# Will this change to a Trainium2 kernel pass its check?

The kernel runs 3 model parts in a row (falcon, hunyuan, whisper) on the 8 cores of one Trainium2 chip. It is written with Tile and Bass and kept as a source tree under src/, which a build step joins into one file. The check builds it, runs it in the instruction-level simulator with the race detector on, and compares the outputs with a reference. The source before the change passes.

## The change

~~~diff
--- a/src/common/handover.py
+++ b/src/common/handover.py
@@ -25,7 +25,7 @@
             n = min(width, self.cols - c0)
             if n > 0:
                 src = rows[64 * h:64 * h + SHARE * n_tiles, :n]
-                tokens_to_all(self.batch, self.x[c][:, :, c0:c0 + n], src)
+                tokens_to_all(self.batch, self.x[c][:, :, c0:c0 + n], src, counted=True)
                 self.sent.append(slice(c0, c0 + n))
                 self.layer.nc.vector.tensor_copy(self.own[at:at + SHARE * n_tiles, c0:c0 + n], src)
     def finish(self, c):
--- a/src/common/norms.py
+++ b/src/common/norms.py
@@ -29,14 +29,14 @@
     for bank, on_act, ks in groups:
         for i, k in enumerate(ks):
             scale_shift(L.nc, out(k), bank[:, i, :], scale(k), shift(k), on_act)
-def rms_heads(L, z, out, squares, sums, engine=None, meanwhile=None):
+def head_roots(L, z, squares, sums):
     nc, (rows, heads, width) = L.nc, z.shape
     sums = sums.next()[0:rows, 0:heads]
     for i in range(heads):
         nc.scalar.activation(squares.next()[0:rows, :], z[:, i, :], ACT.Square, accum_out=sums[:, i:i + 1])
     rsqrt(nc, sums, sums, L.eps, 1.0 / width)
-    if meanwhile is not None:
-        meanwhile()
-    (engine or nc.gpsimd).tensor_tensor(out, z, repeated(sums, width), ALU.mult)
+    return sums
+def scale_heads(engine, out, z, roots):
+    engine.tensor_tensor(out, z, repeated(roots, z.shape[2]), ALU.mult)
     return out
 
--- a/src/common/ownership.py
+++ b/src/common/ownership.py
@@ -8,6 +8,6 @@
     send(L, out, in_, alone, rearrange="R (S j) t f -> S (t j) R f", sizes={"j": SHARE, "t": in_.shape[1]})
 def tokens_to_columns(L, out, in_):
     send(L, out, in_, rearrange="R (t j) (S n) -> S (R j) t n", sizes={"j": SHARE, "n": out.shape[2]})
-def tokens_to_all(batch, out, in_):
-    batch.send(out, in_, repeat="R (t a) f -> S (R a) t f", sizes={"t": out.shape[1]})
+def tokens_to_all(batch, out, in_, counted=False):
+    batch.send(out, in_, counted, repeat="R (t a) f -> S (R a) t f", sizes={"t": out.shape[1]})
 
--- a/src/falcon/mlp.py
+++ b/src/falcon/mlp.py
@@ -100,16 +100,15 @@
     end = len(blocks) - 1
     batch_ends = (2, end) if last else (end,)
     L.hand_over.reserve(c, len(batch_ends))
-    L.exchange.open([b.parts for b in blocks] + [b.rows for b in blocks], 2 * len(blocks), counted=True)
+    L.exchange.open([b.parts for b in blocks] + [b.rows for b in blocks], len(blocks) + len(store_after), counted=True)
     def pass_on(n):
-        rows, cols = blocks[n].rows, blocks[n].cols
-        slot = lambda r: rows[:, r, cols]
-        L.hand_over.send(c, slot(0), blocks[n].lo, blocks[n].width)
+        L.hand_over.send(c, blocks[n].rows[:, 0, blocks[n].cols], blocks[n].lo, blocks[n].width)
         if n in batch_ends:
             L.hand_over.finish(c)
-        stored = store_after.get(n)
-        store = (lambda: store_rows(L, stored[0], c, stored[1])) if stored else None
-        to_rank_0(L, slot, slot(0), [rows[:, 1:, cols]], store, in_place=True)
+    def collect(n):
+        rows, lo = store_after[n]
+        slot = lambda r: rows[:, r, :]
+        to_rank_0(L, slot, slot(0), [rows[:, 1:, :]], lambda: store_rows(L, rows, c, lo), in_place=True)
     def compute(n):
         send_partials(L, blocks[n], down_block(L, blocks[n]))
     def finish(n, on_pe=False):
@@ -118,8 +117,9 @@
         guest, enter = L.fill.emit, L.arena.enter
         run_steps(
             (compute, 0), (guest,), (compute, 1), (guest,), (finish, 0), (pass_on, 0), (compute, 2), (guest,), (finish, 1),
-            (compute, 3), (pass_on, 1), (guest,), (compute, 4), (enter, "f_end"),
+            (pass_on, 1), (compute, 3), (guest,), (compute, 4), (enter, "f_end"),
             (guest,), (finish, 2, True), (pass_on, 2), (guest,), (finish, 3, True), (pass_on, 3), (finish, 4, True), (pass_on, 4),
+            (collect, 1), (collect, 2), (collect, 4),
         )
         L.fill.drain()
     else:
@@ -128,6 +128,9 @@
             finish(n)
             if n:
                 pass_on(n - 1)
+            if n - 1 in store_after:
+                collect(n - 1)
         pass_on(end)
+        collect(end)
     L.exchange.close()
 
--- a/src/hunyuan/cross.py
+++ b/src/hunyuan/cross.py
@@ -2,7 +2,7 @@
 from src.common.elementwise import add, mul, repeated
 from src.common.exchange import send
 from src.common.matmul import accumulate, contract, turn, turn_blocks
-from src.common.norms import rms_heads, rsqrt
+from src.common.norms import head_roots, rsqrt, scale_heads
 from src.common.ordering import scoped
 from src.common.softmax import divide_by_sum, negated_max
 from src.common.types import ACT, BF16, F32
@@ -23,7 +23,8 @@
     contract(nc, bank[:], [(L.memT[:, k, 128 * i:128 * i + 128], L.wckv[:, :, k, :]) for k in range(8)])
     add(nc, z[:], bank[:].rearrange("p a (h e) -> p (a h) e", e=E), L.bckv[:].rearrange("p (a e) -> p a e", e=E))
     nc.gpsimd.tensor_copy(L.vc[:, i, :, 0:E], z[:, 2:4, :])
-    L.kn[i] = rms_heads(L, z[:, 0:2, :], L.zn.next()[:, 0:2, :], L.squares, L.square_sums)
+    roots = head_roots(L, z[:, 0:2, :], L.squares, L.square_sums)
+    L.kn[i] = scale_heads(nc.gpsimd, L.zn.next()[:, 0:2, :], z[:, 0:2, :], roots)
 @scoped
 def text_gain(L):
     nc = L.nc
--- a/src/hunyuan/layer.py
+++ b/src/hunyuan/layer.py
@@ -27,7 +27,7 @@
     L.m01, L.part01, L.mod01 = L.keep("m01", [128, 8, 22]), L.keep("part01", [128, 22]), L.keep("mod01", [128, 22])
     L.m2, L.part2 = L.keep("m2", [128, 8, 11]), L.keep("part2", [128, 11])
     L.exchange.reserve([L.m01])
-    first_section(L)
+    first_section(L, behind=x.tile(0)[:, 0:1])
     alloc_qkv_phase(L)
     alloc_heads(L)
     for unit in (begin_mod01, mod01, first_rows, finish_mod01, first_tiles, more_tiles):
@@ -75,10 +75,10 @@
     nc.gpsimd.memset(L.vc[:, :, :, E:E + 1], 1.0)
     nc.gpsimd.memset(L.kc[64:128, :, :], 0.0)
     run_steps(
-        (qkv_norm, L, 0), (qkv_matmul, L, 1), (qk_turn, L, 0), (qkv_norm, L, 1), (qkv_matmul, L, 2), (ln_moments, L, 1, 0, 3),
-        (qk_turn, L, 1), (qkv_norm, L, 2), (qkv_matmul, L, 3), (qk_turn, L, 2), (ln_moments, L, 1, 3), (ln_roots, L, 1),
-        (ln_apply, L, 4), (ln_apply, L, 5), (qkv_norm, L, 3), (mod2, L), (turn_tiles, L, 4, 5), (qkv_matmul, L, 4), (qk_turn, L, 3),
-        (qkv_norm, L, 4), (qkv_matmul, L, 5), (qkv_norm, L, 5), (early_max, L, 1), (qk_turn, L, 4), (qk_turn, L, 5),
+        (qkv_norm, L, 0), (qkv_matmul, L, 1), (qkv_norm, L, 1), (qk_turn, L, 0), (qkv_matmul, L, 2), (qkv_norm, L, 2), (qk_turn, L, 1),
+        (ln_moments, L, 1, 0, 3), (qkv_matmul, L, 3), (qkv_norm, L, 3), (qk_turn, L, 2), (ln_moments, L, 1, 3), (ln_roots, L, 1),
+        (early_max, L, 0), (ln_apply, L, 4), (ln_apply, L, 5), (mod2, L), (qk_turn, L, 3), (turn_tiles, L, 4, 5), (qkv_matmul, L, 4),
+        (qkv_norm, L, 4), (qkv_matmul, L, 5), (qkv_norm, L, 5), (qk_turn, L, 4), (early_max, L, 1), (qk_turn, L, 5),
     )
     self_attention(L, lambda: keep_warm(L, 3, "pv"), lambda: text_turn(L))
 def output(L):
--- a/src/hunyuan/plan.py
+++ b/src/hunyuan/plan.py
@@ -48,13 +48,13 @@
 def head_vectors(L):
     L.head_rows = Rows(L.heads, L.keep("head_rows", [20, E], BF16), tuple(HEAD_COLUMNS), E)
     return [L.head_rows.load(L.ins)]
-def first_section(L):
+def first_section(L, behind):
     L.wm01, m01 = w_mod(L, 0, 2 * D, "w_mod01", pieces=2)
     L.wm2, m2 = w_mod(L, 2 * D, D, "w_mod2")
     w_q, w_k, w_v = w_qkv(L)
     L.stream.section("hunyuan_first", [
-        cond_row(L), [w_q, w_v], m01, [*mod01_bias(L), *head_vectors(L)], m2, [w_k, *qkv_bias(L)],
-    ])
+        cond_row(L), m01, [w_q, w_v], [*mod01_bias(L), *head_vectors(L)], m2, [w_k, *qkv_bias(L)],
+    ], behind=behind)
 def text_section(L):
     L.stream.section("hunyuan_text", [text(L), late_vectors(L)])
 def load_o(L):
--- a/src/hunyuan/qkv.py
+++ b/src/hunyuan/qkv.py
@@ -1,17 +1,16 @@
 from src.common.arena import BankRing, Ring, Shelf
 from src.common.elementwise import add
 from src.common.matmul import accumulate, contract, turn_blocks
-from src.common.norms import normalise, rms_heads, rsqrt, scale_groups, turn_groups
+from src.common.norms import head_roots, normalise, rsqrt, scale_groups, scale_heads, turn_groups
 from src.common.ordering import scoped
 from src.common.types import ACT, BF16, F32, P
-from src.hunyuan.attn import early_max
 from src.hunyuan.config import D, E, KT, NT, SL, T
 GROUPS = (
     (range(0, 4), [(D // 4 * i, D // 4 * (i + 1)) for i in range(4)]),
     (range(4, 6), [(0, 512), (1024, D), (512, 768), (768, 1024)]),
 )
 def alloc_qkv_phase(L):
-    L.xn, L.acc, L.qn = {}, {}, {}
+    L.xn, L.acc, L.qk_z, L.qk_roots = {}, {}, {}, {}
     L.ln_stats = [L.keep("ln_stats", [P, len(tts), 27]) for tts, _ in GROUPS]
     L.st = {tt: stats[:, i, :] for stats, (tts, _) in zip(L.ln_stats, GROUPS) for i, tt in enumerate(tts)}
     L.xh = Ring(L, "xh", [P, D], BF16, 4)
@@ -68,16 +67,17 @@
         contract(nc, v[:], [(h, L.wqkv[2][:, k, :])], opens=k == 0, closes=k == KT - 1)
 @scoped
 def qkv_norm(L, tt):
-    nc, (qk, v), z = L.nc, L.acc[tt], L.z.next()
+    nc, (qk, v) = L.nc, L.acc[tt]
+    z = L.qk_z[tt] = L.z.next()
     by_head = lambda ap: ap.rearrange("p (a e) -> p a e", e=E)
     add(nc, z[:], qk[:].rearrange("p a (h e) -> p (a h) e", e=E), by_head(L.bqkv[:, 0:2 * SL]))
     add(nc, L.V[:, tt, :, 0:E], by_head(v[:]), by_head(L.bqkv[:, 2 * SL:3 * SL]))
-    last = {"engine": nc.vector, "meanwhile": lambda: early_max(L, 0)} if tt == NT - 1 else {}
-    L.qn[tt] = rms_heads(L, z[:], L.zn.next()[:], L.squares, L.square_sums, **last)
+    L.qk_roots[tt] = head_roots(L, z[:], L.squares, L.square_sums)
 @scoped
 def qk_turn(L, tt):
-    nc, bank = L.nc, L.turn_banks.next()
-    turn_blocks(L, bank[0:E], [L.qn[tt][:, i, :] for i in range(4)])
+    nc, bank, zn = L.nc, L.turn_banks.next(), L.zn.next()
+    scale_heads(nc.vector, zn[:], L.qk_z[tt][:], L.qk_roots[tt])
+    turn_blocks(L, bank[0:E], [zn[:, i, :] for i in range(4)])
     cols = slice(P * tt, P * tt + P)
     nc.scalar.copy(L.qT[0:E, :, cols], bank[0:E, 0:2, :])
     nc.scalar.activation(L.kT[0:E, :, cols], bank[0:E, 2:4, :], ACT.Copy, scale=L.gk[:, 0:1])
~~~

## Review

The diff moves the head scaling from qkv_norm into qk_turn, so L.z tiles and the roots in L.square_sums now live from one step to a later one. Where are the rings L.z, L.zn, L.squares and L.square_sums built, with how many slots, and which lines in src/ take from them or call early_max?

~~~text
$ grep -rnE 'L\.z\b|L\.zn\b|square_sums|L\.squares|early_max|qk_z|"zn?"|\.qn\b' src
src/hunyuan/cross.py:22:    nc, bank, z = L.nc, L.bank("text_kv", [128, 2, SL], F32, i), L.z.next()
src/hunyuan/cross.py:26:    L.kn[i] = rms_heads(L, z[:, 0:2, :], L.zn.next()[:, 0:2, :], L.squares, L.square_sums)
src/hunyuan/layer.py:9:from src.hunyuan.attn import alloc_attention, early_max, self_attention
src/hunyuan/layer.py:81:        (qkv_norm, L, 4), (qkv_matmul, L, 5), (qkv_norm, L, 5), (early_max, L, 1), (qk_turn, L, 4), (qk_turn, L, 5),
src/hunyuan/attn.py:53:def early_max(L, n):
src/hunyuan/attn.py:55:        maxima(L, n, 0, i, L.bank("early_max", [P, NB], F32, (n, i)))
src/hunyuan/qkv.py:7:from src.hunyuan.attn import early_max
src/hunyuan/qkv.py:14:    L.xn, L.acc, L.qn = {}, {}, {}
src/hunyuan/qkv.py:18:    L.z = Ring(L, "z", [P, 4, E], F32, 3)
src/hunyuan/qkv.py:19:    L.zn = Ring(L, "zn", [P, 4, E], BF16, 4)
src/hunyuan/qkv.py:20:    L.squares = L.kept.ring("squares", [P, E], BF16, 2)
src/hunyuan/qkv.py:21:    L.square_sums = L.kept.ring("square_sums", [P, 4], F32, 4)
src/hunyuan/qkv.py:71:    nc, (qk, v), z = L.nc, L.acc[tt], L.z.next()
src/hunyuan/qkv.py:75:    last = {"engine": nc.vector, "meanwhile": lambda: early_max(L, 0)} if tt == NT - 1 else {}
src/hunyuan/qkv.py:76:    L.qn[tt] = rms_heads(L, z[:], L.zn.next()[:], L.squares, L.square_sums, **last)
src/hunyuan/qkv.py:80:    turn_blocks(L, bank[0:E], [L.qn[tt][:, i, :] for i in range(4)])
src/common/memory_map.py:37:    "zn": (36, 2.75, "f_end", "h_out"), "z": (43.5, 4.125, "f_end", "h_out"), "text": (127.25, 13.5, "h_qkv", "h_out"),
src/common/memory_map.py:74:        "early_max": ((0, 1, 2), (3, 4, 5)), "late_max": ((0, 1, 2), (0, 1, 5)), "max": (0, 1), "scores": (2, 4), "row": (7,), "pv": (6,),
~~~

The grep answered: qkv.py lines 18 to 21 give three z slots, four zn slots, two squares and four square_sums; early_max is at attn.py line 53 and uses a bank named early_max. The diff moves early_max 0 from inside qkv_norm 5 to before qkv_matmul 4. Which query and key columns does attn.py read in early_max 0, and so which qk_turn steps must come first?

~~~text
$ cat -n src/hunyuan/attn.py | sed -n '1,75p'
1	from src.common.arena import BankRing, Ring
2	from src.common.matmul import contract
3	from src.common.ordering import run_steps, scoped
4	from src.common.ownership import heads_to_tokens
5	from src.common.softmax import divide_by_sum, negated_max
6	from src.common.types import ACT, ALU, BF16, F32, NB, P
7	from src.hunyuan.config import E, NT, SL, T
8	Q = T // 2
9	class Unit:
10	    def __init__(self, L, half, head, mix):
11	        self.half, self.head, self.mix, self.neg = half, head, mix, L.neg.next()
12	def alloc_attention(L):
13	    L.max_banks = BankRing(L, "max", [P, NB], F32)
14	    L.score_banks = BankRing(L, "scores", [P, 2, NB], F32)
15	    L.pt = Ring(L, "pt", [P, NT, Q], BF16, 3)
16	    L.mix = Ring(L, "mix", [P, 3, SL], BF16, 2)
17	    L.neg = L.kept.ring("neg", [P, 3, 2], F32, 4)
18	    L.neg_bf = L.kept.ring("neg_bf", [P, 3], BF16, 4)
19	    L.rec = L.kept.ring("rec", [P, 3], F32, 2)
20	    mixes = [L.mix.next() for _ in range(2)]
21	    L.units = [Unit(L, half, head, mixes[half]) for half in range(2) for head in range(2)]
22	def maxima(L, n, part, i, bank=None):
23	    u, cut = L.units[n], 512 if n < 2 else 384
24	    keys = slice(cut, T) if part else slice(0, cut)
25	    bank = bank or L.max_banks.next()
26	    scores = bank[:, 0:keys.stop - keys.start]
27	    q0 = Q * u.half + P * i
28	    contract(L.nc, scores, [(L.qT[:, u.head, q0:q0 + P], L.kT[:, u.head, keys])])
29	    negated_max(L.nc, u.neg[:, i, part:part + 1], scores)
30	def max_row(L, n):
31	    nc, u, row, neg = L.nc, L.units[n], L.bank("row", [P, Q], F32), L.neg_bf.next()
32	    nc.vector.tensor_tensor(neg[:], u.neg[:, :, 0], u.neg[:, :, 1], ALU.min)
33	    for i in range(3):
34	        contract(nc, row[96:97, P * i:P * i + P], [(neg[:, i:i + 1], L.ident[:])])
35	    nc.scalar.copy(L.qT[96:97, u.head, Q * u.half:Q * u.half + Q], row[96:97, :])
36	def exp_scores(L, n, k):
37	    u, bank = L.units[n], L.score_banks.next()
38	    if k == 0:
39	        u.pt = L.pt.next()
40	    for j in range(2):
41	        keys = slice(P * (2 * k + j), P * (2 * k + j) + P)
42	        contract(L.nc, bank[:, j, 0:Q], [(L.kT[:, u.head, keys], L.qT[:, u.head, Q * u.half:Q * u.half + Q])])
43	    L.nc.scalar.activation(u.pt[:, 2 * k:2 * k + 2, :], bank[:, :, 0:Q], ACT.Exp)
44	def weigh_values(L, n, i):
45	    u = L.units[n]
46	    if i == 0:
47	        u.pv = L.bank("pv", [P, 3, E + 1], F32)
48	    contract(L.nc, u.pv[:, i, :], [(u.pt[:, k, P * i:P * i + P], L.V[:, k, u.head, :]) for k in range(NT)])
49	    if i == 2:
50	        cols = slice(E * u.head, E * u.head + E)
51	        divide_by_sum(L.nc, u.mix[:, :, cols], u.pv[:, :, 0:E], u.pv[:, :, E], L.rec.next()[:])
52	@scoped
53	def early_max(L, n):
54	    for i in range(3):
55	        maxima(L, n, 0, i, L.bank("early_max", [P, NB], F32, (n, i)))
56	@scoped
57	def self_attention(L, second, last):
58	    def E_(n, k):
59	        exp_scores(L, n, k)
60	    def V(n, i):
61	        weigh_values(L, n, i)
62	    def M(n, part, i):
63	        maxima(L, n, part, i)
64	    def R(n):
65	        max_row(L, n)
66	    def X(half):
67	        heads_to_tokens(L, L.mixg[half][:], L.units[2 * half].mix[:], alone=half == 1)
68	    for n in range(2):
69	        for i in range(3):
70	            maxima(L, n, 1, i, L.bank("late_max", [P, NB], F32, (n, i)))
71	        if n == 0:
72	            second()
73	            R(0)
74	    run_steps(
75	        (E_, 0, 0), (R, 1), (M, 2, 0, 0), (E_, 0, 1), (M, 2, 1, 0), (M, 2, 0, 1), (E_, 0, 2), (M, 2, 1, 1), (M, 2, 0, 2),
~~~

attn.py lines 22 to 28 answer it: unit 0 reads kT columns 0 to 511 and qT from column Q * half, and the new list puts early_max 0 ahead of qk_turn 3, which writes columns 384 to 511 if P is 128. The hazards are that early read, the early_max banks, the z slots and the square_sums slots. Where do kT, z and the banks lie, and who shares their places?

~~~text
$ cat -n src/common/memory_map.py | sed -n '1,80p'
1	from src.common.types import KB
2	SBUF_BYTES = 207 * KB + 512
3	PHASES = (
4	    "f_ln", "f_att0", "f_att1", "f_up0", "f_down0", "f_up1", "f_down1", "f_end",
5	    "h_qkv", "h_att", "h_out", "h_cq", "h_co", "h_norm", "h_up", "h_down",
6	    "w_self", "w_cross", "w_mlp",
7	)
8	class Region:
9	    def __init__(self, lo, size, first, last):
10	        self.lo, self.size, self.used = int(lo), int(size), 0
11	        self.first, self.last = PHASES.index(first), PHASES.index(last)
12	def regions_of(layer, table):
13	    return {f"{layer}.{name}": Region(lo * KB, size * KB, first, last) for name, (lo, size, first, last) in table.items()}
14	FALCON = {
15	    "w_q": (0, 8, "f_ln", "f_att1"), "w_k": (8, 8, "f_ln", "f_att1"), "w_v": (16, 8, "f_ln", "f_att1"),
16	    "qk": (24, 8, "f_ln", "f_att1"), "v": (32, 4.5, "f_ln", "f_att1"), "alibi": (36.5, 16, "f_ln", "f_att1"),
17	    "w_o": (52.5, 64, "f_ln", "f_att1"),
18	    "early": (116.5, 32, "f_ln", "f_ln"),
19	    "neg": (148.5, 12, "f_ln", "f_att1"), "weights": (160.5, 6, "f_ln", "f_att1"), "wT": (166.5, 6, "f_ln", "f_att1"),
20	    "hag01": (172.5, 16, "f_ln", "f_att0"), "hag2": (188.5, 8, "f_ln", "f_att1"),
21	    "ln": (196.5, 2, "f_ln", "f_ln"), "keep": (198.5, 7.5, "f_ln", "f_end"),
22	    "x2_0": (116.5, 4, "f_att1", "f_down0"), "x2_1": (120.5, 4, "f_att1", "f_end"),
23	    "xn2": (124.5, 2, "f_att1", "f_up0"), "send2": (126.5, 4, "f_att0", "f_up0"),
24	    "b_down": (130.5, 2, "f_att1", "f_up0"), "b_o": (196.5, 2, "f_att0", "f_up0"),
25	    "w_up0": (132.5, 16, "f_att0", "f_up1"), "w_up1": (0, 16, "f_up0", "f_up1"), "w_down": (16, 32, "f_up0", "f_down1"),
26	    "h2_0": (172.5, 16, "f_att1", "f_up0"), "h2_1": (52.5, 16, "f_up0", "f_up1"),
27	    "hid_0": (188.5, 8, "f_up0", "f_down0"), "hid_1": (68.5, 8, "f_up1", "f_down1"),
28	    "stage": (76.5, 16, "f_down0", "f_end"), "parts": (94.5, 16, "f_down0", "f_end"),
29	    "rows": (148.5, 16, "f_down0", "f_end"), "sum4": (168.5, 8, "f_down0", "f_end"),
30	}
31	HUNYUAN = {
32	    "x_lo": (176.5, 11, "f_down0", "h_qkv"), "x_hi": (52.5, 5.5, "f_down1", "h_qkv"), "x_own": (124.5, 2.75, "f_down0", "h_out"),
33	    "w_q": (48, 3.78125, "f_down1", "h_qkv"), "w_k": (11, 3.78125, "f_down1", "h_qkv"), "w_v": (188.5, 3.78125, "f_down1", "h_qkv"),
34	    "w_mod01": (127.25, 11, "f_down1", "f_down1"), "w_mod2": (140.75, 5.5, "f_down1", "h_qkv"),
35	    "b_qkv": (58, 1.03125, "f_down1", "h_qkv"), "keep": (194, 4.5, "f_down1", "h_down"), "heads": (110.5, 8.09375, "f_down1", "h_att"),
36	    "xh": (0, 11, "f_down1", "h_qkv"), "hT": (16, 16.5, "f_end", "h_qkv"),
37	    "zn": (36, 2.75, "f_end", "h_out"), "z": (43.5, 4.125, "f_end", "h_out"), "text": (127.25, 13.5, "h_qkv", "h_out"),
38	    "pt": (176.5, 13.5, "h_att", "h_att"), "mix": (190, 2.0625, "h_att", "h_att"),
39	    "Kall": (94.25, 8, "h_qkv", "h_co"), "Vall": (102.25, 5.5625, "h_qkv", "h_co"), "mixg": (78.5, 5.5, "h_qkv", "h_out"),
40	    "w_o": (146.25, 30.25, "h_qkv", "h_out"), "w_cq": (0, 30.25, "h_att", "h_cq"), "w_co": (48, 30.25, "h_att", "h_co"),
41	    "keep2": (198.5, 5.125, "h_qkv", "h_down"),
42	    "mixT": (30.5, 2.0625, "h_out", "h_out"), "u": (33, 3, "h_out", "h_out"),
43	    "xpT": (113.3125, 4.125, "h_out", "h_up"), "x1T": (117.4375, 4.125, "h_out", "h_co"), "x1b": (121.5625, 2.0625, "h_out", "h_cq"),
44	    "cross": (30.5, 17.4375, "h_cq", "h_norm"), "w_mod345": (127.25, 16.5, "h_cq", "h_co"), "w_up": (146.25, 16.5, "h_cq", "h_up"),
45	    "qc": (78.5, 3, "h_cq", "h_co"), "cT": (81.5, 2.0625, "h_cq", "h_norm"), "x2rows": (83.5625, 2.75, "h_cq", "h_up"),
46	    "rall": (86.3125, 3, "h_cq", "h_up"), "x2tok": (89.3125, 2.0625, "h_cq", "h_down"), "cAll": (176.5, 16.5, "h_cq", "h_up"),
47	    "gate": (0, 5.5, "h_co", "h_norm"), "w_down": (5.5, 16.5, "h_norm", "h_down"), "hid": (22, 9, "h_up", "h_down"),
48	    "part": (31, 8.25, "h_down", "h_down"), "u3": (39.25, 4.5, "h_up", "h_up"), "xb": (45.5, 2.0625, "h_up", "h_up"),
49	    "t4": (39.25, 5.5, "h_down", "h_down"), "o": (44.75, 0.75, "h_down", "h_down"),
50	    "recv": (48, 16.5, "h_up", "h_down"), "outg": (64.5, 13.75, "h_up", "h_down"),
51	}
52	WHISPER = {
53	    "x": (162.75, 2.75, "h_up", "w_self"), "rows": (165.5, 4, "h_up", "w_mlp"),
54	    "w_k": (91.5, 6.25, "h_up", "w_self"), "w_v": (97.75, 6.25, "h_up", "w_self"), "w_q": (104, 6.25, "h_up", "w_self"),
55	    "gb_a": (110.25, 2.5, "h_up", "w_self"), "gb_cm": (142.5, 2.5, "h_up", "w_self"), "w_o": (138.75, 3.75, "h_up", "w_self"),
56	    "w_ck": (117.5, 6.25, "h_up", "w_cross"), "mem": (123.75, 15, "h_up", "w_cross"),
57	    "w_cq": (146.25, 6.25, "h_down", "w_cross"), "w_cv": (152.5, 6.25, "h_down", "w_cross"), "w_co": (158.75, 3.75, "h_down", "w_cross"),
58	    "w_up": (176.5, 12.5, "h_down", "w_mlp"), "w_down": (48, 12.5, "w_self", "w_mlp"),
59	    "memT": (0, 15, "w_self", "w_cross"), "Vaug": (15, 7.5, "w_self", "w_cross"), "KTp": (22.5, 4.5, "w_self", "w_cross"),
60	    "act_self": (78.5, 8.25, "h_down", "w_self"),
61	    "rec": (27, 15.75, "w_self", "w_mlp"), "act": (60.5, 18, "w_self", "w_mlp"), "act2": (78.5, 3.5, "w_cross", "w_mlp"),
62	    "pT": (189, 5.75, "w_cross", "w_cross"),
63	    "const": (169.5, 2.5, "h_up", "w_mlp"), "keep": (194.75, 3, "w_self", "w_mlp"),
64	}
65	PROGRAM = {"const": (206, 1.5, "f_ln", "w_mlp")}
66	REGIONS = {
67	    **regions_of("falcon", FALCON), **regions_of("hunyuan", HUNYUAN), **regions_of("whisper", WHISPER), **regions_of("program", PROGRAM),
68	}
69	PSUM = {
70	    "falcon": {"acc": (0, 1), "s": (2, 3, 4), "pt": (5, 6), "o": (7,), "mlp": (0, 2, 1, 3), "sum": (7, 6), "warm": (7,)},
71	    "hunyuan": {
72	        "cond": (5,), "mod01": (6,), "heads": (7,), "mod2": (7,), "warm": (7,),
73	        "ln": (0, 1, 2), "qk": (3, 4), "v": (5, 6), "turn": (7,),
74	        "early_max": ((0, 1, 2), (3, 4, 5)), "late_max": ((0, 1, 2), (0, 1, 5)), "max": (0, 1), "scores": (2, 4), "row": (7,), "pv": (6,),
75	        "text": (0, 1), "text_kv": (4, 5), "late_vectors": (6,), "residual": (1, 2), "mix": (3,), "text_gain": (6,), "o": (0, 1, 2),
76	        "cq": (0, 1), "rms": (2,), "cross": (3, 4, 7, 3, 0, 1, 4, 7), "turn_p": (5,), "cross_pv": (6,), "mix2": (2,),
77	        "co": (0, 1, 7), "mod345": (3,), "mean": (3,), "gate": (5, 6, 5), "var": (4,), "bias_up": (7,),
78	        "up": (0, 1, 2, 3, 4, 5), "rows": (6, 7), "down": ((0, 1, 2), (3, 4, 5)), "sum": (0,),
79	    },
80	    "whisper": {"k0": (0,), "k1": (1,), "k2": (2,), "t0": (3,), "S0": (4,), "S0a": (4,), "S0b": (5,), "S1": (6,), "S1a": (6,), "S1b": (7,)},
~~~

memory_map.py line 35 gives a hunyuan heads region at 110.5 from f_down1 on, and line 17 a falcon w_o from 52.5 to 116.5 until f_att1; line 74 puts early_max 0 on banks 0 to 2, as ln in line 73. Region names do not show kT's place. Which rows does qk_turn write, and how do qkv_norm and the z ring sit in qkv.py?

~~~text
$ cat -n src/hunyuan/qkv.py | sed -n '9,86p'
9	GROUPS = (
10	    (range(0, 4), [(D // 4 * i, D // 4 * (i + 1)) for i in range(4)]),
11	    (range(4, 6), [(0, 512), (1024, D), (512, 768), (768, 1024)]),
12	)
13	def alloc_qkv_phase(L):
14	    L.xn, L.acc, L.qn = {}, {}, {}
15	    L.ln_stats = [L.keep("ln_stats", [P, len(tts), 27]) for tts, _ in GROUPS]
16	    L.st = {tt: stats[:, i, :] for stats, (tts, _) in zip(L.ln_stats, GROUPS) for i, tt in enumerate(tts)}
17	    L.xh = Ring(L, "xh", [P, D], BF16, 4)
18	    L.z = Ring(L, "z", [P, 4, E], F32, 3)
19	    L.zn = Ring(L, "zn", [P, 4, E], BF16, 4)
20	    L.squares = L.kept.ring("squares", [P, E], BF16, 2)
21	    L.square_sums = L.kept.ring("square_sums", [P, 4], F32, 4)
22	    L.ln_banks = BankRing(L, "ln", [P, 1024], BF16)
23	    L.qk_banks = BankRing(L, "qk", [P, 2, SL], F32)
24	    L.v_banks = BankRing(L, "v", [P, SL], F32)
25	    L.turn_banks = BankRing(L, "turn", [P, 4, P], BF16)
26	def alloc_heads(L):
27	    nc, heads = L.nc, Shelf(L, "heads")
28	    L.qT, L.kT = heads.tile("qT", [P, 2, T], BF16), heads.tile("kT", [P, 2, T], BF16)
29	    L.V = heads.tile("V", [P, NT, 2, E + 1], BF16)
30	    nc.gpsimd.memset(L.qT[64:128, :, :], 0.0)
31	    nc.gpsimd.memset(L.kT[64:128, :, :], 0.0)
32	    nc.gpsimd.memset(L.kT[96:97, :, :], 1.0)
33	    nc.gpsimd.memset(L.V[:, :, :, E:E + 1], 1.0)
34	@scoped
35	def ln_moments(L, group, first=0, last=4):
36	    tts, parts = GROUPS[group]
37	    for i in range(first, last):
38	        for tt in tts:
39	            L.nc.vector.bn_stats(L.st[tt][:, 6 * i:6 * i + 6], L.x.tile(tt)[:, slice(*parts[i])])
40	    if last == len(parts):
41	        for tt in tts:
42	            L.nc.vector.bn_aggr(L.st[tt][:, 24:26], L.st[tt][:, 0:24])
43	@scoped
44	def ln_roots(L, group):
45	    stats = L.ln_stats[group]
46	    rsqrt(L.nc, stats[:, :, 26], stats[:, :, 25], L.eps)
47	@scoped
48	def ln_apply(L, tt):
49	    st = L.st[tt]
50	    L.xn[tt] = L.xh.next()
51	    normalise(L.nc, L.xn[tt][:], L.x.tile(tt), st[:, 24:25], st[:, 26:27])
52	@scoped
53	def turn_tiles(L, *tts):
54	    width = P * len(tts)
55	    view = lambda bank: bank[:, 0:4 * width].rearrange("p (k c) -> p k c", c=width)
56	    groups = [(view(L.ln_banks.next()), act, range(k, min(k + 4, KT))) for k, act in ((0, False), (4, True), (8, False))]
57	    turn_groups(L, groups, lambda k: [L.xn[tt][:, k::KT] for tt in tts])
58	    cols = slice(P * tts[0], P * tts[0] + width)
59	    scale, shift = (lambda k: L.mod01[:, KT + k:KT + k + 1]), (lambda k: L.mod01[:, k:k + 1])
60	    scale_groups(L, groups, lambda k: L.hT[:, k, cols], scale, shift)
61	@scoped
62	def qkv_matmul(L, tt):
63	    nc = L.nc
64	    qk, v = L.acc[tt] = L.qk_banks.next(), L.v_banks.next()
65	    for k in range(KT):
66	        h = L.hT[:, k, P * tt:P * tt + P]
67	        accumulate(nc, [(qk[:, i, :], h, L.wqkv[i][:, k, :], i == 0 and k == 0, k == KT - 1) for i in range(2)])
68	        contract(nc, v[:], [(h, L.wqkv[2][:, k, :])], opens=k == 0, closes=k == KT - 1)
69	@scoped
70	def qkv_norm(L, tt):
71	    nc, (qk, v), z = L.nc, L.acc[tt], L.z.next()
72	    by_head = lambda ap: ap.rearrange("p (a e) -> p a e", e=E)
73	    add(nc, z[:], qk[:].rearrange("p a (h e) -> p (a h) e", e=E), by_head(L.bqkv[:, 0:2 * SL]))
74	    add(nc, L.V[:, tt, :, 0:E], by_head(v[:]), by_head(L.bqkv[:, 2 * SL:3 * SL]))
75	    last = {"engine": nc.vector, "meanwhile": lambda: early_max(L, 0)} if tt == NT - 1 else {}
76	    L.qn[tt] = rms_heads(L, z[:], L.zn.next()[:], L.squares, L.square_sums, **last)
77	@scoped
78	def qk_turn(L, tt):
79	    nc, bank = L.nc, L.turn_banks.next()
80	    turn_blocks(L, bank[0:E], [L.qn[tt][:, i, :] for i in range(4)])
81	    cols = slice(P * tt, P * tt + P)
82	    nc.scalar.copy(L.qT[0:E, :, cols], bank[0:E, 0:2, :])
83	    nc.scalar.activation(L.kT[0:E, :, cols], bank[0:E, 2:4, :], ACT.Copy, scale=L.gk[:, 0:1])
~~~

attn.py lines 22 to 28 had early_max 0 read kT columns 0 to 511 and qT from column 0, while memory_map.py did not say which region holds kT. Where are qT and kT made, and which lines in src/ write, clear or read them?

~~~text
$ grep -rnE '\bqT\b|\bkT\b|"heads"|alloc_heads|^(P|NB|T|E|NT)\b.*=' src
src/hunyuan/config.py:2:T, D, H, E = 768, 1408, 16, 88
src/hunyuan/config.py:4:NT = T // 128
src/hunyuan/layer.py:19:from src.hunyuan.qkv import alloc_heads, alloc_qkv_phase, ln_apply, ln_moments, ln_roots, qk_turn, qkv_matmul, qkv_norm, turn_tiles
src/hunyuan/layer.py:26:    L.heads = Columns(L.keep("heads", [E, sum(HEAD_COLUMNS.values())]), HEAD_COLUMNS)
src/hunyuan/layer.py:32:    alloc_heads(L)
src/hunyuan/attn.py:28:    contract(L.nc, scores, [(L.qT[:, u.head, q0:q0 + P], L.kT[:, u.head, keys])])
src/hunyuan/attn.py:35:    nc.scalar.copy(L.qT[96:97, u.head, Q * u.half:Q * u.half + Q], row[96:97, :])
src/hunyuan/attn.py:42:        contract(L.nc, bank[:, j, 0:Q], [(L.kT[:, u.head, keys], L.qT[:, u.head, Q * u.half:Q * u.half + Q])])
src/hunyuan/vectors.py:39:    L.head_rows.turn(L, L.bank("heads", [128, 32], BF16))
src/hunyuan/qkv.py:26:def alloc_heads(L):
src/hunyuan/qkv.py:27:    nc, heads = L.nc, Shelf(L, "heads")
src/hunyuan/qkv.py:28:    L.qT, L.kT = heads.tile("qT", [P, 2, T], BF16), heads.tile("kT", [P, 2, T], BF16)
src/hunyuan/qkv.py:30:    nc.gpsimd.memset(L.qT[64:128, :, :], 0.0)
src/hunyuan/qkv.py:31:    nc.gpsimd.memset(L.kT[64:128, :, :], 0.0)
src/hunyuan/qkv.py:32:    nc.gpsimd.memset(L.kT[96:97, :, :], 1.0)
src/hunyuan/qkv.py:82:    nc.scalar.copy(L.qT[0:E, :, cols], bank[0:E, 0:2, :])
src/hunyuan/qkv.py:83:    nc.scalar.activation(L.kT[0:E, :, cols], bank[0:E, 2:4, :], ACT.Copy, scale=L.gk[:, 0:1])
src/whisper/config.py:2:T = 96
src/whisper/self_attn.py:20:    kT = L.act.tile("kT", [128, 3, T], BF16)
src/whisper/self_attn.py:24:    nc.scalar.copy(kT[:], pk[:])
src/whisper/self_attn.py:31:    return kT, v
src/whisper/self_attn.py:34:def self_attention(L, kT, v):
src/whisper/self_attn.py:42:        contract(nc, s5[:, h, :], [(QB[:, p, s, :], kT[:, p, :])], opens=False, closes=h == GH - 1)
src/whisper/self_attn.py:55:        contract(nc, t5[:, pair * p:min(pair * (p + 1), tq)], [(kT[:, p, :], queries)], opens=False, closes=False)
src/common/memory_map.py:35:    "b_qkv": (58, 1.03125, "f_down1", "h_qkv"), "keep": (194, 4.5, "f_down1", "h_down"), "heads": (110.5, 8.09375, "f_down1", "h_att"),
src/common/memory_map.py:72:        "cond": (5,), "mod01": (6,), "heads": (7,), "mod2": (7,), "warm": (7,),
src/common/memory_map.py:82:INTERLEAVED = ((("falcon", ("mlp",)), ("hunyuan", ("cond", "mod01", "heads"))),)
src/common/types.py:4:P = 128
src/common/types.py:5:NB = 512
src/falcon/config.py:2:T, D, DH, F = 1024, 2048, 64, 8192
~~~

qkv.py lines 28 to 33 make qT and kT on a heads shelf and fill only rows 64 to 127 before lines 82 and 83 write rows 0 to 87, E being 88. INTERLEAVED appears at memory_map.py line 82. Where do Shelf, BankRing, bank and run_steps live?

~~~text
$ grep -rnE 'INTERLEAVED|class (BankRing|Ring|Shelf|Arena)|def (bank|run_steps|scoped|keep_warm|rsqrt|enter|section|behind|open|close|reserve|send|to_rank_0|store_rows)\b|behind' src
src/hunyuan/layer.py:138:    load_down(L, behind=L.rall[:])
src/hunyuan/plan.py:67:def load_mod345_up(L, behind):
src/hunyuan/plan.py:70:    L.stream.plain("w_mod345", [*m345, *L.wup.loads(by_tile(L.ins["w_up"]))], behind)
src/hunyuan/plan.py:71:def load_down(L, behind):
src/hunyuan/plan.py:73:    L.stream.plain("hunyuan_down", L.wdn.loads(by_tile(L.ins["w_down"])), behind)
src/common/handover.py:14:    def reserve(self, c, batches=1):
src/common/handover.py:20:    def send(self, c, rows, lo, width):
src/common/handover.py:37:    def reserve(self):
src/common/handover.py:40:    def send(self, part):
src/common/arena.py:4:class Arena:
src/common/arena.py:11:    def enter(self, first, last=None):
src/common/arena.py:22:    def bank(self, name, shape, dtype, bank):
src/common/arena.py:25:    def close(self):
src/common/arena.py:28:class Shelf:
src/common/arena.py:40:class Ring:
src/common/arena.py:49:class BankRing:
src/common/stream.py:14:    def open(self, engine, ap):
src/common/stream.py:30:    def section(self, name, items, after=None, behind=None):
src/common/stream.py:31:        if behind is not None:
src/common/stream.py:32:            hold_until(self.nc.sync, behind)
src/common/stream.py:49:    def plain(self, name, loads, behind=None):
src/common/stream.py:51:            if behind is not None:
src/common/stream.py:52:                hold_until(self.nc.sync, behind)
src/common/stream.py:59:    def close(self, ins):
src/common/memory_map.py:82:INTERLEAVED = ((("falcon", ("mlp",)), ("hunyuan", ("cond", "mod01", "heads"))),)
src/common/memory_map.py:94:    for host, guest in INTERLEAVED:
src/common/constants.py:22:def keep_warm(L, n, use="warm", cols=NB):
src/common/exchange.py:7:    def reserve(self, buffers, sends=1):
src/common/exchange.py:9:    def open(self, buffers, sends, counted=False):
src/common/exchange.py:19:    def close(self):
src/common/exchange.py:34:    def send(self, out, in_, counted=False, **pattern):
src/common/exchange.py:43:def send(L, out, in_, alone=False, **pattern):
src/common/exchange.py:59:def to_rank_0(L, slot, in_, acquire, store=None, in_place=False):
src/common/program.py:18:    def bank(self, use, shape, dtype, i=0):
src/common/program.py:28:    def close(self):
src/common/norms.py:13:def rsqrt(nc, out, in_, eps, scale=1.0):
src/common/ordering.py:2:def scoped(fn):
src/common/ordering.py:15:def run_steps(*steps):
src/falcon/traffic.py:20:    load_w_down(L, behind=L.recv[1][:])
src/falcon/traffic.py:49:    load_w_o(L, 0, behind=L.hag[0][:])
(52 lines in all)
~~~

qkv.py showed no writer of kT rows 0 to 63 before qk_turn at lines 82 and 83, so an early_max 0 placed ahead of qk_turn 3 would read those rows at columns 384 to 511 unwritten. Does a library file say how a read of unwritten or reused memory is met, at build or in the simulator?

~~~text
$ grep -rnE '[Uu]ninit|unwritten|never written|not written|read before|before (it was |being )?writ|stale|released tile' lib/concourse
(library or docs, not printed)
~~~

The greps placed run_steps at ordering.py line 15, Shelf, Ring and BankRing at arena.py lines 28 to 49, and a library switch for checking uninitialised reads at timeline_sim.py line 176; how the check treats reused bytes was not shown. Do Shelf.tile and BankRing.next in arena.py give fresh tiles, and could early_max 0 on banks 0 to 2 block the ln bank ring?

~~~text
$ cat -n src/common/arena.py | sed -n '1,62p'
1	from src.common.memory_map import PHASES, REGIONS, check_map
2	from src.common.types import KB, P, bytes_of
3	BANK_BYTES = 2048
4	class Arena:
5	    def __init__(self, tc, stack):
6	        check_map()
7	        self.sbuf = stack.enter_context(tc.sbuf_pool(name="arena", bufs=1))
8	        self.psum = stack.enter_context(tc.psum_pool(name="banks", bufs=1))
9	        self.serial = 0
10	        self.enter(PHASES[0])
11	    def enter(self, first, last=None):
12	        self.now = PHASES.index(first), PHASES.index(last or first)
13	    def unique(self, name):
14	        self.serial += 1
15	        return f"{name}_{self.serial}"
16	    def tile(self, name, shape, dtype, region, at=0):
17	        r, need = REGIONS[region], bytes_of(shape, dtype)
18	        assert at % 32 == 0 and at + need <= r.size, f"{name}: {at} + {need} bytes do not fit into {region} ({r.size})"
19	        assert r.first <= self.now[1] and self.now[0] <= r.last, f"{name}: {region} does not live in {PHASES[self.now[0]]}"
20	        r.used = max(r.used, at + need)
21	        return self.sbuf.tile(shape, dtype, name=self.unique(name), offset=r.lo + at)
22	    def bank(self, name, shape, dtype, bank):
23	        assert shape[0] <= P and BANK_BYTES * bank + bytes_of(shape, dtype) <= 8 * BANK_BYTES, (name, shape, bank)
24	        return self.psum.tile(shape, dtype, name=self.unique(name), offset=BANK_BYTES * bank)
25	    def close(self):
26	        slack = {name: (r.size, r.used) for name, r in REGIONS.items() if r.size - r.used >= KB}
27	        assert not slack, f"(bytes, used): {slack}"
28	class Shelf:
29	    def __init__(self, L, *regions):
30	        self.L, self.used = L, dict.fromkeys(regions, 0)
31	    def take(self, size):
32	        region = next((r for r, used in self.used.items() if used + size <= self.L.size_of(r)), None)
33	        assert region, f"no {size} bytes left in {self.used}"
34	        at, self.used[region] = self.used[region], self.used[region] + size
35	        return region, at
36	    def tile(self, name, shape, dtype):
37	        return self.L.sb(name, shape, dtype, *self.take(bytes_of(shape, dtype)))
38	    def ring(self, name, shape, dtype, n):
39	        return Ring(self.L, name, shape, dtype, n, *self.take(n * bytes_of(shape, dtype)))
40	class Ring:
41	    def __init__(self, L, name, shape, dtype, n, region=None, at=0):
42	        self.L, self.name, self.shape, self.dtype = L, name, shape, dtype
43	        self.n, self.region, self.at, self.turn = n, region or name, at, 0
44	    def next(self):
45	        at, self.turn = self.at + self.turn % self.n * bytes_of(self.shape, self.dtype), self.turn + 1
46	        return self.L.sb(self.name, self.shape, self.dtype, self.region, at)
47	    def all(self):
48	        return [self.next() for _ in range(self.n)]
49	class BankRing:
50	    def __init__(self, L, use, shape, dtype):
51	        self.L, self.use, self.shape, self.dtype, self.turn = L, use, shape, dtype, 0
52	    def next(self):
53	        i, self.turn = self.turn % len(self.L.banks(self.use)), self.turn + 1
54	        return self.L.bank(self.use, self.shape, self.dtype, i)
~~~

The library grep before pointed to timeline_sim.py line 176 for a check of uninitialised reads without its effect on bytes that an earlier tensor filled. Do the library lines on that check speak of memory that was allotted anew to another tensor?

~~~text
$ grep -rnE 'uninitialized_reads|uninitialized|now another|reallocat|overwritten by another|poison|mark_uninit|wrong tensor' lib/concourse
(library or docs, not printed)
~~~

The grep in src/ placed scoped at line 2 and run_steps at line 15 of ordering.py. Does run_steps call the units in the listed order, so that early_max 0 is emitted before qk_turn 3, or does it rearrange them by what they read and write?

~~~text
$ cat -n src/common/ordering.py | sed -n '1,30p'
1	from concourse import mybir
2	def scoped(fn):
3	    def run(L, *args, **kw):
4	        tag = "_".join([fn.__name__, *(str(a) for a in args if isinstance(a, (int, str)))])
5	        with L.nc.named_scope(tag):
6	            return fn(L, *args, **kw)
7	    return run
8	def start_after(tc, inst, before, reason):
9	    info = mybir.DependencyInfo(mybir.DependencyClass.Sync, mybir.DependencyReason.DATA)
10	    tc.add_manual_dep(inst, before.ins.name, info, reason=reason)
11	def apart(tc, inst, other, reason):
12	    tc.declare_no_dep(inst.ins, getattr(other, "ins", other), reason=reason)
13	def hold_until(engine, ap):
14	    return engine.keepalive_nop([engine.lower_ap(ap)])
15	def run_steps(*steps):
16	    for fn, *args in steps:
17	        fn(*args)
18	class Fill:
19	    def __init__(self):
20	        self.units = []
21	    def add(self, fn, *args):
22	        self.units.append((fn, args))
23	    def emit(self, n=1):
24	        for _ in range(min(n, len(self.units))):
25	            fn, args = self.units.pop(0)
26	            fn(*args)
27	    def drain(self):
28	        self.emit(len(self.units))
~~~

ordering.py lines 15 to 17 call the units in listed order, and arena.py lines 16 to 24 make a fresh tile at a fixed offset without filling it; kT on heads lies over the end of w_o if qT is placed first. The library lines on that check of uninitialised reads did not settle reused bytes. Do the docs say what happens when a tile is read where it has no writer?

~~~text
$ grep -rnE '[Uu]ninit|[Uu]nwritten|never (been )?written|no writer|not been written|[Pp]oison|another tile|another tensor|stale|before (it is|any|its|being) (first )?writ' docs
(library or docs, not printed)
~~~

The docs grep pointed to 02-tile.md lines 63 and 64 for two tiles on the same bytes and a report by the simulator at the read. Does the text there say whether a read of bytes last filled by another tile is refused at compile, reported when run, or let through?

~~~text
$ cat -n docs/trainium-docs/programming-models/02-tile.md | sed -n '48,72p'
(library or docs, not printed)
~~~

02-tile.md, at lines 48 and 64, says that the first write of a tile placed with offset= waits for the last use of any tile that was written there before it, and that when a value which a loop's body both writes and carries over to its next pass shares bytes with another tile the body writes, the compile may let it pass and the simulator alone reports it, at the read; it did not spell out this plain case, so a report here is likely. The early read stands on printed lines; exchange counts and the stream order stay open. Does the check stop at early_max 0?

## Verdict

1. The change moves early_max 0 from qkv_norm 5 to the step list, before ln_apply 4, and moves qk_turn 3 forward from after qkv_matmul 4 to directly after mod2.
2. attn.py lines 22 to 28: unit 0 reads kT columns 0 to 511 with all 128 rows. qkv.py lines 81 to 83: qk_turn 3 writes columns 384 to 511, rows 0 to 87. Before, qk_turn 3 stood ahead of qkv_norm 5 (layer.py hunk).
3. ordering.py lines 15 to 17 call the steps as listed, so the matmul precedes that writer. The fills at qkv.py lines 31 and 32 cover rows 64 to 127. Rows 0 to 63 are unwritten.
4. qT takes 2 * 768 * 2 = 3072 bytes, so kT lies at 113.5 to 116.5 KB, inside the region of falcon w_o (52.5 to 116.5, memory_map.py lines 17 and 35). The bytes likely belong to w_o. Finite stale values would only alter a softmax maximum, but the simulator likely reports the read.
5. z has three slots: qkv_norm 3, 4 and 5 reuse those that qk_turn 0, 1 and 2 have read. square_sums has four; qkv_norm 4 and 5 follow qk_turn 0 and 1. Both slot hazards are closed.
6. Banks 0 to 2 are shared by ln and early_max; arena.py makes a fresh tile each time, listed order being acyclic. This sharing is likely harmless.
7. Open, unread: exchange counts, counted handover sends, collect in place, hold on the sync queue. Step 3 weighs most.

Forecast: bad read.

## The check

~~~text
tile_stack_falcon_hunyuan_whisper.py: 49 modules, 2963 lines
E   concourse.bass_interp.WorkerFailure: Worker process crashed during simulation: 1 (exit code 1), 2 (exit code 1), 3 (exit code 1), 4 (exit code 1), 5 (exit code 1), 7 (exit code 1), 8 (exit code 1)
E   Worker 1 raised RuntimeError: Attempt to read data for sbuf tensor kT_432_4424 (id: 288) accessed memory that's potentially conflicting with
E     - w_o_44_173 (debug: Some(OpDebugInfo(OpDebugInfoData { op_name: None, tensorizer_id: None, filename: Some("tile_stack_falcon_hunyuan_whisper.py"), lineno: Some(136), bass_funcname: Some("common_arena__Arena.tile"), kernel_name: Some("test_tile_stack_falcon_hunyuan_whisper:timed_kernel"), 
E    [len(self.mem_ids) = 621]
E   caused by RuntimeError: in instruction I-6777: OpDebugInfo(OpDebugInfoData { op_name: None, tensorizer_id: None, filename: Some("tile_stack_falcon_hunyuan_whisper.py"), lineno: Some(319), bass_funcname: Some("common_matmul__contract"), kernel_name: Some("test_tile_stack_falcon_hunyuan_whisper:timed_kernel/hunyuan_attn__early_max_0"), 
E   (The other workers' errors are in this exception's `raised`, and on stderr.)
1 failed
~~~

## Finding the cause

The check did stop at early_max 0: instruction I-6777 under scope hunyuan_attn__early_max_0 read kT where w_o_44_173 still lay. The exchange counts stayed open. Where do the changed lines of layer.py now put early_max 0, qk_turn 3, mod2 and turn_tiles?

~~~text
$ cat -n src/hunyuan/layer.py | sed -n '22,84p'
22	def start(L, x, x_next, host):
23	    L.x, L.x_next = x, x_next
24	    L.eps, L.modT = L.eps_of[EPS], L.keep("modT", [128, 66])
25	    L.cols = Columns(L.keep("cols", [128, sum(COLUMNS.values())]), COLUMNS)
26	    L.heads = Columns(L.keep("heads", [E, sum(HEAD_COLUMNS.values())]), HEAD_COLUMNS)
27	    L.m01, L.part01, L.mod01 = L.keep("m01", [128, 8, 22]), L.keep("part01", [128, 22]), L.keep("mod01", [128, 22])
28	    L.m2, L.part2 = L.keep("m2", [128, 8, 11]), L.keep("part2", [128, 11])
29	    L.exchange.reserve([L.m01])
30	    first_section(L, behind=x.tile(0)[:, 0:1])
31	    alloc_qkv_phase(L)
32	    alloc_heads(L)
33	    for unit in (begin_mod01, mod01, first_rows, finish_mod01, first_tiles, more_tiles):
34	        host.fill.add(unit, L)
35	def begin_mod01(L):
36	    silu_cond(L)
37	    ln_moments(L, 0)
38	def mod01(L):
39	    mod_matvec(L, "mod01", L.wm01, [slice(t, D, KT) for t in range(KT)], L.part01[:])
40	    gather(L, L.m01[:], L.part01[:])
41	    ln_roots(L, 0)
42	    turn_head_vectors(L)
43	def first_rows(L):
44	    for tt in range(4):
45	        ln_apply(L, tt)
46	def finish_mod01(L):
47	    mod_finish(L, L.m01[:], L.mod01[:], L.b01[:])
48	    scale = L.mod01[:, KT:]
49	    L.nc.vector.tensor_scalar(scale, scale, 1.0, None, ALU.add)
50	def first_tiles(L):
51	    L.hT = L.sb("hT", [128, KT, T], BF16, "hT")
52	    turn_tiles(L, 0, 1)
53	def more_tiles(L):
54	    turn_tiles(L, 2, 3)
55	    qkv_matmul(L, 0)
56	def mod2(L):
57	    mod_matvec(L, "mod2", L.wm2, COLS[0:KT], L.part2[:])
58	    gather(L, L.m2[:], L.part2[:])
59	def mod345(L):
60	    mod_matvec(L, "mod345", L.wm345, COLS, L.part345[:])
61	    gather(L, L.m345[:], L.part345[:])
62	def add_b_co(L):
63	    add(L.nc, L.x1T[:], L.x1T[:], repeated(L.cols("b_co", 0, KT), OWN))
64	def attention(L):
65	    nc = L.nc
66	    L.Kall = L.sb("Kall", [128, 8, 2, M_TXT], BF16, "Kall")
67	    L.Vall = L.sb("Vall", [128, 8, 2, 2, E + 1], BF16, "Vall")
68	    L.mixg = Ring(L, "mixg", [HALF, 8, SL], BF16, 2).all()
69	    L.exchange.open([L.m2, L.Kall, L.Vall, *L.mixg], 5)
70	    text_section(L)
71	    load_o(L)
72	    alloc_attention(L)
73	    L.kc = L.keep("kc", [128, 2, M_TXT], BF16)
74	    L.vc = L.keep("vc", [128, 2, 2, E + 1], BF16)
75	    nc.gpsimd.memset(L.vc[:, :, :, E:E + 1], 1.0)
76	    nc.gpsimd.memset(L.kc[64:128, :, :], 0.0)
77	    run_steps(
78	        (qkv_norm, L, 0), (qkv_matmul, L, 1), (qkv_norm, L, 1), (qk_turn, L, 0), (qkv_matmul, L, 2), (qkv_norm, L, 2), (qk_turn, L, 1),
79	        (ln_moments, L, 1, 0, 3), (qkv_matmul, L, 3), (qkv_norm, L, 3), (qk_turn, L, 2), (ln_moments, L, 1, 3), (ln_roots, L, 1),
80	        (early_max, L, 0), (ln_apply, L, 4), (ln_apply, L, 5), (mod2, L), (qk_turn, L, 3), (turn_tiles, L, 4, 5), (qkv_matmul, L, 4),
81	        (qkv_norm, L, 4), (qkv_matmul, L, 5), (qkv_norm, L, 5), (qk_turn, L, 4), (early_max, L, 1), (qk_turn, L, 5),
82	    )
83	    self_attention(L, lambda: keep_warm(L, 3, "pv"), lambda: text_turn(L))
84	def output(L):
~~~

The message names kT and w_o_44_173 in early_max 0 and says nothing of the exchange, whose counts the change also alters in mlp.py and ownership.py. What do open, send with counted and to_rank_0 in exchange.py count?

~~~text
$ cat -n src/common/exchange.py | sed -n '1,80p'
1	from concourse import bass
2	from concourse.libnrt import TRN2_NUM_CORES_PER_NODE, PhysicalAddress, get_dma_mask_from_physical, logical_to_physical_core_id
3	from src.common.types import CHIP, ENG, N_CORES
4	class Exchange:
5	    def __init__(self, tc):
6	        self.tc, self.nc, self.block, self.cc, self.reserved = tc, tc.nc, None, None, []
7	    def reserve(self, buffers, sends=1):
8	        self.reserved.append((buffers, sends))
9	    def open(self, buffers, sends, counted=False):
10	        self.close()
11	        for more, n in self.reserved:
12	            buffers, sends = [*buffers, *more], sends + n
13	        self.reserved.clear()
14	        shared = list({b.tensor.name: b[:] for b in buffers}.values())
15	        self.block = self.tc.collective(replica_groups=CHIP, shared_outs=shared, sems=sends + counted)
16	        self.cc = self.block.__enter__()
17	        self.count_sem = self.cc.sems[-1] if counted else None
18	        self.left, self.counted, self.sources = list(self.cc.sems[:sends]), 0, []
19	    def close(self):
20	        if self.block is not None:
21	            assert not self.left, f"{len(self.left)} sends of the block were not made"
22	            if self.sources:
23	                self.cc.wait_inc(self.count_sem, self.counted, acquire_for_writing=self.sources, block_collective=True)
24	            self.block.__exit__(None, None, None)
25	            self.block = None
26	    def take_sem(self):
27	        return self.left.pop(0)
28	    def beside_signals(self, inst):
29	        for signal in self.cc.barrier_signals:
30	            self.tc.declare_no_dep(inst.ins, signal, reason="a part that this core alone writes")
31	class Batch:
32	    def __init__(self, L):
33	        self.exchange, self.sem, self.inc = L.exchange, L.exchange.take_sem(), 0
34	    def send(self, out, in_, counted=False, **pattern):
35	        x = self.exchange
36	        how = {"local_sem": x.count_sem} if counted else {}
37	        self.inc += x.cc.remote_dma_broadcast_einops(out, in_, remote_sem=self.sem, **how, **pattern)
38	        if counted:
39	            x.counted += x.nc.gpsimd.remote_dma_broadcast_local_sem_inc
40	            x.sources.append(in_)
41	    def wait(self, buffers, alone=False):
42	        self.exchange.cc.wait_inc(self.sem, self.inc, acquire=buffers, block_collective=alone)
43	def send(L, out, in_, alone=False, **pattern):
44	    batch = Batch(L)
45	    batch.send(out, in_, **pattern)
46	    batch.wait([out], alone)
47	def gather(L, out, in_):
48	    send(L, out, in_, repeat="R p f -> S p R f")
49	def scatter(L, out, in_, alone=False):
50	    send(L, out, in_, alone, rearrange="R p S f -> S p R f")
51	ARMS = 2 * TRN2_NUM_CORES_PER_NODE
52	def rank_of(arm):
53	    return arm.logical % N_CORES
54	def core_at(arm, rank):
55	    logical = (arm.logical - rank_of(arm) + rank) % TRN2_NUM_CORES_PER_NODE
56	    return PhysicalAddress.from_phys(logical_to_physical_core_id(logical, arm.node_id_4, trn_type="TRN2"))
57	def engines_to(source, target):
58	    return get_dma_mask_from_physical(source.phys, target.phys)
59	def to_rank_0(L, slot, in_, acquire, store=None, in_place=False):
60	    x, sem, arrive = L.exchange, L.exchange.take_sem(), {}
61	    for arm in x.tc.SwitchCoreId([ENG.Pool, ENG.SP] if store else [ENG.Pool], n=ARMS):
62	        rank, root = rank_of(arm), core_at(arm, 0)
63	        masks = {r: engines_to(core_at(arm, r), root) for r in range(in_place, N_CORES)}
64	        arrive.setdefault(rank, sum(m.bit_count() for m in masks.values()))
65	        assert arrive[rank] == sum(m.bit_count() for m in masks.values())
66	        if rank in masks:
67	            trigger = x.cc.remote_dma(
68	                slot(rank), in_, remote_sem=sem, pid=root.pnc, routing_id=root.rid, dma_engine_mask=masks[rank]
69	            )
70	            if in_place:
71	                x.beside_signals(trigger)
72	        if rank == 0:
73	            x.cc.wait_inc(sem, arrive[rank], acquire=acquire)
74	            if store:
75	                store()
76	def to_partner(L, moves, acquire):
77	    x, sem, share = L.exchange, L.exchange.take_sem(), 16 // len(moves)
78	    for arm in x.tc.SwitchCoreId([ENG.Pool], n=ARMS):
79	        peer = core_at(arm, rank_of(arm) ^ 1)
80	        assert engines_to(arm.pa, peer) == 0xFFFF, "the cores of a pair reach each other over every engine"
~~~

The diff passes counted=True from handover.py through tokens_to_all to batch.send, which the message does not touch. How does handover.py build its batch, and what does finish close or wait for?

~~~text
$ cat -n src/common/handover.py | sed -n '1,60p'
1	from src.common.exchange import Batch, gather
2	from src.common.ownership import SHARE, tokens_to_all
3	from src.common.types import BF16, N_CORES, P
4	class RowsHandOver:
5	    HALF = 1024
6	    def __init__(self, layer, regions, chunks, cols, own_region):
7	        self.layer, self.regions, self.chunks, self.cols, self.own_region = layer, regions, chunks, cols, own_region
8	        self.x = {}
9	    def tile(self, t):
10	        c = 0
11	        while t >= self.chunks[c]:
12	            t, c = t - self.chunks[c], c + 1
13	        return self.x[c][:, t, :]
14	    def reserve(self, c, batches=1):
15	        self.x[c] = self.layer.sb("x", [P, self.chunks[c], self.cols], BF16, self.regions[c])
16	        if c == 0:
17	            self.own = self.layer.sb("x_own", [SHARE * sum(self.chunks), self.cols], BF16, self.own_region)
18	        self.layer.exchange.reserve([self.x[c]], batches)
19	        self.batch, self.sent = None, []
20	    def send(self, c, rows, lo, width):
21	        n_tiles, at = self.chunks[c], SHARE * sum(self.chunks[:c])
22	        self.batch = self.batch or Batch(self.layer)
23	        for h in range(2):
24	            c0 = self.HALF * h + lo
25	            n = min(width, self.cols - c0)
26	            if n > 0:
27	                src = rows[64 * h:64 * h + SHARE * n_tiles, :n]
28	                tokens_to_all(self.batch, self.x[c][:, :, c0:c0 + n], src, counted=True)
29	                self.sent.append(slice(c0, c0 + n))
30	                self.layer.nc.vector.tensor_copy(self.own[at:at + SHARE * n_tiles, c0:c0 + n], src)
31	    def finish(self, c):
32	        self.batch.wait([self.x[c][:, t, cols] for t in range(self.chunks[c]) for cols in self.sent])
33	        self.batch, self.sent = None, []
34	class ColumnsHandOver:
35	    def __init__(self, layer, region, rows, width):
36	        self.layer, self.region, self.rows, self.width = layer, region, rows, width
37	    def reserve(self):
38	        self.buffer = self.layer.sb("x", [P, N_CORES, self.width], BF16, self.region)
39	        self.layer.exchange.reserve([self.buffer])
40	    def send(self, part):
41	        gather(self.layer, self.buffer[:], part)
42	    def all_rows(self):
43	        return self.buffer[:].rearrange("p r f -> p (r f)")
44	    def x(self, cols):
45	        return self.all_rows()[:self.rows, :cols]
~~~

The message does not touch the falcon side of the change, in src/falcon/mlp.py. Which blocks, rows slots and store_after entries does the changed down step use, and does its number of counted sends match what open is given?

~~~text
$ cat -n src/falcon/mlp.py | sed -n '58,136p'
58	    tokens = lambda f, i: hid[f][:].rearrange("p (r i) -> p i r", i=CT)[:, i, :]
59	    cols = lambda f: L.w_down[:, f, :].rearrange("p (h n) -> p h n", h=2)[:, :, block.lo:block.lo + width]
60	    steps = []
61	    for i, bank in enumerate(L.mlp_banks):
62	        ps = bank[:, :2 * width].rearrange("p (h n) -> p h n", h=2)
63	        empty = lambda i=i, ps=ps: L.nc.scalar.copy(stage[:, :, i, :], ps)
64	        steps.append(Step(bank, ps, [(tokens(f, i), cols(f)) for f in range(FT)], empty, [stage] if i == CT - 1 else []))
65	    L.pipelines.run("down", steps, [*hid, *L.w_down.tiles()])
66	    return stage
67	def send_partials(L, block, stage):
68	    batch = Batch(L)
69	    for h in range(2):
70	        batch.send(block.parts[64 * h:64 * h + 64], stage[:, h], counted=True, rearrange="R (S a) i f -> S (a i) R f")
71	    batch.wait([block.parts[:]])
72	def finish_block(L, block, on_pe=False):
73	    width, parts, out = block.width, block.parts, block.rows[:, 0, block.cols]
74	    residual = L.x2[block.c][:].rearrange("p n f -> p (n f)")[:, block.lo:block.lo + width]
75	    if on_pe:
76	        how = {"bank": L.bank("sum", [P, width], F32, block.slot % 2)[:]}
77	    else:
78	        how = {"scratch": L.sb("sum4", [P, 4, width], F32, "sum4", 4 * KB * (block.slot % 2))[:]}
79	    L.exchange.beside_signals(finish_sums(L, out, parts, residual, **how))
80	def store_rows(L, rows, c, lo):
81	    out = L.out[c * CTOK:(c + 1) * CTOK, :].rearrange("(t r a) (h n) -> h t a r n", t=CT, r=N_CORES, h=2)
82	    for h in range(2):
83	        for t in range(CT):
84	            p0 = 64 * h + SHARE * t
85	            L.nc.sync.dma_start(out=out[h, t, :, :, lo:lo + rows.shape[2]], in_=rows[p0:p0 + SHARE])
86	def blocks_of(L, c):
87	    stores = [(HB, HB), (HB,), (HB // 2, HB // 2)] if c == CHUNKS - 1 else [(HB, HB), (HB, HB)]
88	    blocks, store_after, lo = [], {}, 0
89	    for widths in stores:
90	        store_lo = lo
91	        rows = L.sb("rows", [P, N_CORES, sum(widths)], BF16, "rows", 2 * N_CORES * lo)
92	        for width in widths:
93	            blocks.append(Block(L, c, lo, width, len(blocks), rows, lo - store_lo))
94	            lo += width
95	        store_after[len(blocks) - 1] = (rows, store_lo)
96	    return blocks, store_after
97	def down_chunk(L, c):
98	    last = c == CHUNKS - 1
99	    blocks, store_after = blocks_of(L, c)
100	    end = len(blocks) - 1
101	    batch_ends = (2, end) if last else (end,)
102	    L.hand_over.reserve(c, len(batch_ends))
103	    L.exchange.open([b.parts for b in blocks] + [b.rows for b in blocks], len(blocks) + len(store_after), counted=True)
104	    def pass_on(n):
105	        L.hand_over.send(c, blocks[n].rows[:, 0, blocks[n].cols], blocks[n].lo, blocks[n].width)
106	        if n in batch_ends:
107	            L.hand_over.finish(c)
108	    def collect(n):
109	        rows, lo = store_after[n]
110	        slot = lambda r: rows[:, r, :]
111	        to_rank_0(L, slot, slot(0), [rows[:, 1:, :]], lambda: store_rows(L, rows, c, lo), in_place=True)
112	    def compute(n):
113	        send_partials(L, blocks[n], down_block(L, blocks[n]))
114	    def finish(n, on_pe=False):
115	        finish_block(L, blocks[n], on_pe)
116	    if last:
117	        guest, enter = L.fill.emit, L.arena.enter
118	        run_steps(
119	            (compute, 0), (guest,), (compute, 1), (guest,), (finish, 0), (pass_on, 0), (compute, 2), (guest,), (finish, 1),
120	            (pass_on, 1), (compute, 3), (guest,), (compute, 4), (enter, "f_end"),
121	            (guest,), (finish, 2, True), (pass_on, 2), (guest,), (finish, 3, True), (pass_on, 3), (finish, 4, True), (pass_on, 4),
122	            (collect, 1), (collect, 2), (collect, 4),
123	        )
124	        L.fill.drain()
125	    else:
126	        for n in range(end + 1):
127	            compute(n)
128	            finish(n)
129	            if n:
130	                pass_on(n - 1)
131	            if n - 1 in store_after:
132	                collect(n - 1)
133	        pass_on(end)
134	        collect(end)
135	    L.exchange.close()
~~~

The lines read give close the one wait on the shared count (exchange.py line 23), and mlp.py line 103 opens one semaphore per send_partials and per collect, which matches the steps in down_chunk; no hazard showed there. What does the check return once early_max 0 follows qk_turn 3 in layer.py line 80?

The message names a read of kT_432_4424 that met bytes of w_o_44_173, in a contract under scope hunyuan_attn__early_max_0. attn.py lines 23 to 28 read kT columns 0 to 511 for unit 0. qkv.py qk_turn 3 writes columns 384 to 511 in rows 0 to 87; alloc_heads fills just rows 64 to 127. The changed list at layer.py line 80 puts early_max 0 before qk_turn 3, and run_steps calls its entries in order. The matmul thus read rows 0 to 63 of those columns while the falcon w_o weights were still there: no earlier step had written those rows of kT. Before the change, early_max 0 ran inside qkv_norm 5, after qk_turn 3. The moved entry on line 80 set it off.

~~~diff
--- a/src/hunyuan/layer.py
+++ b/src/hunyuan/layer.py
@@ -77,7 +77,7 @@
     run_steps(
         (qkv_norm, L, 0), (qkv_matmul, L, 1), (qkv_norm, L, 1), (qk_turn, L, 0), (qkv_matmul, L, 2), (qkv_norm, L, 2), (qk_turn, L, 1),
         (ln_moments, L, 1, 0, 3), (qkv_matmul, L, 3), (qkv_norm, L, 3), (qk_turn, L, 2), (ln_moments, L, 1, 3), (ln_roots, L, 1),
-        (early_max, L, 0), (ln_apply, L, 4), (ln_apply, L, 5), (mod2, L), (qk_turn, L, 3), (turn_tiles, L, 4, 5), (qkv_matmul, L, 4),
+        (ln_apply, L, 4), (ln_apply, L, 5), (mod2, L), (qk_turn, L, 3), (early_max, L, 0), (turn_tiles, L, 4, 5), (qkv_matmul, L, 4),
         (qkv_norm, L, 4), (qkv_matmul, L, 5), (qkv_norm, L, 5), (qk_turn, L, 4), (early_max, L, 1), (qk_turn, L, 5),
     )
     self_attention(L, lambda: keep_warm(L, 3, "pv"), lambda: text_turn(L))
~~~

The kernel likely passes. The kT columns 0 to 511 and qT columns 0 to 383 are written by qk_turn 0 to 3 before early_max 0 reads them, and banks 0 to 2 are taken in listed order by early_max 0 and then by turn_tiles 4 and 5.

~~~text
tile_stack_falcon_hunyuan_whisper.py: 49 modules, 2963 lines
Relative error of output 0 in the simulator: 4.727e-03
Relative error of output 1 in the simulator: 5.481e-03
Relative error of output 2 in the simulator: 7.037e-03
1 passed
~~~

## Why

In src/hunyuan/layer.py the changed step list put early_max 0 before qk_turn 3, and run_steps calls its entries in the listed order. In attn.py, early_max 0 reads kT columns 0 to 511 in all 128 rows; qk_turn 3 in qkv.py writes columns 384 to 511, rows 0 to 87, while alloc_heads had filled only rows 64 to 127 of kT. Rows 0 to 63 of those columns had no earlier writer, and the failing run named kT_432_4424 against falcon's w_o_44_173 under the scope hunyuan_attn__early_max_0. Moving that one entry to just after qk_turn 3, with the rest of the change kept, made the check pass, which isolates the cause. Here early_max 0 failed when listed ahead of qk_turn 3, which writes part of what it reads, and held when it came after qk_turn 0 to 3, whether directly or later inside qkv_norm 5.

Read before the verdict: src/hunyuan/attn.py:1-75, src/common/memory_map.py:1-80, src/hunyuan/qkv.py:9-86, src/common/arena.py:1-62, src/common/ordering.py:1-30, docs/trainium-docs/programming-models/02-tile.md:48-72.
